# Will this change to a Trainium2 kernel pass its check?

The kernel runs 3 model parts in a row (f5, fnetb, gmlpl) on the 8 cores of one Trainium2 chip. It is written with Tile and Bass and kept as a source tree under src/, which a build step joins into one file. The check builds it, runs it in the instruction-level simulator with the race detector on, and compares the outputs with a reference. The source before the change passes.

## The change

~~~diff
--- a/src/f5/config.py
+++ b/src/f5/config.py
@@ -5,6 +5,6 @@
 EPS = 1e-6
 SCALE = 0.125
 PER_CORE = D // CORES
-WARM_MOD, WARM_ROPE, WARM_MIX, WARM_NORM, WARM_END = 60, 14, 30, 16, 12
+WARM_MOD, WARM_ROPE, WARM_MIX, WARM_NORM, WARM_END = 80, 14, 30, 16, 12
 WARM_TOP = 3
 
--- a/src/f5/front.py
+++ b/src/f5/front.py
@@ -13,25 +13,24 @@
     norms.append(first.tile(1))
     first.scale(0, norms[0])
     spread = rope.spread(nc, s, b)
+    norms.append(first.tile(2))
     first.scale(1, norms[1])
-    norms.append(first.tile(2))
-    first.scale(2, norms[2])
-    norms.append(first.tile(3))
-    first.scale(3, norms[3])
     free = rope.turn(nc, arena, s, b, consts, spread)
     cols.turn(nc, s, arena.bank16(2, cols.n), consts)
+    outs = [arena.bank(bank, 6, at=384) for bank in (0, 1)]
+    s.wait(nc.tensor, silu)
+    halves = [modulate.product(nc, s, b, outs[0], 0)]
+    norms.append(first.tile(3))
+    for a in (2, 3, 4):
+        first.scale(a, norms[a])
+        norms += [first.tile(a + 2)] if a < 4 else []
     first.turn(0, {2: cols.ready, 6: free[0], 7: free[1]})
     for a in (1, 2, 3):
         first.turn(a)
-    outs = [arena.bank(bank, 6, at=384) for bank in (6, 7)]
-    s.wait(nc.tensor, silu)
-    halves = [modulate.product(nc, s, b, outs[0], 0)]
-    norms += [first.tile(4), first.tile(5)]
-    first.scale(4, norms[4])
     halves.append(modulate.product(nc, s, b, outs[1], 1))
     own = modulate.own(nc, s, b, outs, halves, early.col("b_mod", 0, 6))
     first.scale(5, norms[5])
-    first.turn(4, {6: own, 7: own})
+    first.turn(4, {0: own})
     first.turn(5)
     consts.fill_rest(nc, s)
     s.keep(*b.w_mod.all(), b.silu[:, :], b.silu16[:, :], *b.x.all(), b.stats[:, :, :, :], b.mv[:, :, :], b.rstd[:, :, :], b.nbias[:, :, :],
~~~

## Review

The diff moves the modulate products in src/f5/front.py from banks 6 and 7 to banks 0 and 1, and the first of them ahead of the turns of first. This look reads the whole of src/f5/front.py before the change: what is first, who else takes banks, and what follows the changed hunk?

~~~text
$ cat -n src/f5/front.py | sed -n '1,60p'
1	from concourse import mybir
2	from src.f5 import modulate, rope
3	from src.f5.config import KT
4	from src.f5.ln1 import FirstNorm
5	ALU = mybir.AluOpType
6	def run(nc, arena, s, b, consts, early, cols):
7	    consts.fill(nc, s)
8	    early.turn(nc, s, arena.bank16(0, early.n), consts, consts.ready)
9	    s.wait(nc.gpsimd, consts.filled)
10	    first = FirstNorm(nc, arena, s, b, consts)
11	    norms = [first.tile(0)]
12	    silu = modulate.silu_cond(nc, s, b, early)
13	    norms.append(first.tile(1))
14	    first.scale(0, norms[0])
15	    spread = rope.spread(nc, s, b)
16	    first.scale(1, norms[1])
17	    norms.append(first.tile(2))
18	    first.scale(2, norms[2])
19	    norms.append(first.tile(3))
20	    first.scale(3, norms[3])
21	    free = rope.turn(nc, arena, s, b, consts, spread)
22	    cols.turn(nc, s, arena.bank16(2, cols.n), consts)
23	    first.turn(0, {2: cols.ready, 6: free[0], 7: free[1]})
24	    for a in (1, 2, 3):
25	        first.turn(a)
26	    outs = [arena.bank(bank, 6, at=384) for bank in (6, 7)]
27	    s.wait(nc.tensor, silu)
28	    halves = [modulate.product(nc, s, b, outs[0], 0)]
29	    norms += [first.tile(4), first.tile(5)]
30	    first.scale(4, norms[4])
31	    halves.append(modulate.product(nc, s, b, outs[1], 1))
32	    own = modulate.own(nc, s, b, outs, halves, early.col("b_mod", 0, 6))
33	    first.scale(5, norms[5])
34	    first.turn(4, {6: own, 7: own})
35	    first.turn(5)
36	    consts.fill_rest(nc, s)
37	    s.keep(*b.w_mod.all(), b.silu[:, :], b.silu16[:, :], *b.x.all(), b.stats[:, :, :, :], b.mv[:, :, :], b.rstd[:, :, :], b.nbias[:, :, :],
38	           b.cs[:, :, :, :], b.cos2[:, :, :], b.sin2[:, :, :], by="pe act dve pool")
39	    s.keep(*arena.banks(*range(8)), by="pe act dve")
~~~

src/f5/front.py lines 4 to 39 show first is a FirstNorm from src/f5/ln1.py, early.turn taking bank 0, cols.turn taking bank 2, and first.turn getting waits keyed by 2, 6 and 7. This look follows the import at line 4: which banks does FirstNorm.turn write for each a, and how are the keyed waits applied?

~~~text
$ cat -n src/f5/ln1.py | sed -n '1,70p'
1	from src.common.norm import Norm
2	from src.f5.config import EPS, KD, KT
3	BY_DVE = (5,)
4	class FirstNorm:
5	    def __init__(self, nc, arena, s, b, consts):
6	        self.nc, self.arena, self.s, self.b, self.consts = nc, arena, s, b, consts
7	        self.ready = [None] * KT
8	    def tile(self, a):
9	        nc, s, b = self.nc, self.s, self.b
10	        norm = Norm(nc, s, EPS, b.stats[:, a, :, :], b.mv[:, a, :], b.rstd[:, a, :], self.consts.minus_half[:, :])
11	        for j in range(2):
12	            norm.part(j, b.x[a][:, j * 512 : (j + 1) * 512])
13	        norm.finish()
14	        return norm
15	    def scale(self, a, norm):
16	        b = self.b
17	        if a in BY_DVE:
18	            self.ready[a] = norm.by_dve(b.x[a], b.x[a])
19	        else:
20	            norm.bias(b.nbias[:, a, :])
21	            self.ready[a] = norm.by_act(b.x[a], b.x[a], b.nbias[:, a, :])
22	    def turn(self, a, free={}):
23	        nc, s, b = self.nc, self.s, self.b
24	        s.wait(nc.tensor, self.ready[a])
25	        for k in range(KD):
26	            s.wait(nc.tensor, free.get(k))
27	            out = self.arena.bank16(k, 128, at=a * 128)
28	            last = nc.tensor.transpose(out, b.x[a][:, k * 128 : (k + 1) * 128], self.consts.eye)
29	        return s.up("pe", last)
~~~

The calls modulate.product and modulate.own in src/f5/front.py lines 28 to 32 are moved or given other banks by the diff. This look opens src/f5/modulate.py: which engine writes outs, what waits stand before the writes, and what own returns?

~~~text
$ cat -n src/f5/modulate.py | sed -n '1,60p'
1	from concourse import mybir
2	from src.f5.config import KD
3	ALU, ACTF = mybir.AluOpType, mybir.ActivationFunctionType
4	def silu_cond(nc, s, b, cols):
5	    cond = cols.col("cond", 0, KD)
6	    s.wait(nc.scalar, cols.ready)
7	    s.wait(nc.vector, s.up("act", nc.scalar.activation(b.silu[:, :], cond, ACTF.Tanh, scale=0.5)))
8	    s.wait(nc.vector, s.up("dve", nc.vector.tensor_scalar(b.silu[:, :], b.silu[:, :], 1.0, 0.5, ALU.add, ALU.mult)))
9	    return s.up("dve", nc.vector.tensor_tensor(b.silu16[:, :], b.silu[:, :], cond, ALU.mult))
10	def product(nc, s, b, out, half):
11	    first = half * KD // 2
12	    for j in range(6):
13	        for k in range(first, first + KD // 2):
14	            last = nc.tensor.matmul(out[:, j : j + 1], b.w_mod[k][:, j * 128 : (j + 1) * 128], b.silu16[:, k : k + 1], start=k == first, stop=k == first + KD // 2 - 1)
15	    return s.up("pe", last)
16	def own(nc, s, b, outs, marks, bias):
17	    s.wait(nc.vector, marks[0])
18	    s.wait(nc.vector, s.up("dve", nc.vector.tensor_tensor(b.mod_own[:, :], outs[0], bias, ALU.add)))
19	    s.wait(nc.vector, marks[1])
20	    return s.up("dve", nc.vector.tensor_tensor(b.mod_own[:, :], outs[1], b.mod_own[:, :], ALU.add), b.mod_own[:, :])
21	def flat(b):
22	    return b.mod[:, :, :].rearrange("p r c -> p (r c)")
23	def one_plus(nc, s, b):
24	    pair = b.mod[:, :, :].rearrange("p r c -> p (r c)").rearrange("p (m k) -> p m k", k=KD)
25	    for m in (1, 4):
26	        last = s.up("dve", nc.vector.tensor_scalar_add(pair[:, m, :], pair[:, m, :], 1.0))
27	    return last
28	def turn_gates(nc, s, b, consts, out):
29	    s.wait(nc.vector, s.up("pe", nc.tensor.transpose(out, flat(b), consts.eye32)))
30	    return s.up("dve", nc.vector.tensor_copy(b.modT[:, :], out), b.modT[:, :])
31	def gates(nc, b, scratch):
32	    nc.sync.dma_start(out=scratch[:, :], in_=b.modT[:, :])
33	    for i, m in enumerate((2, 5)):
34	        row = scratch[8 * m : 8 * m + 8, :].rearrange("k p -> (k p)")
35	        nc.sync.dma_start(out=b.gates[:, i, :], in_=row.partition_broadcast(b.gates.shape[0]))
~~~

The diff calls arena.bank with at=384 and src/f5/front.py line 8 calls arena.bank16. This look greps src/ for arena methods and the warming constant: where are bank, bank16 and banks defined, and who reads WARM_MOD?

~~~text
$ grep -rnE 'def bank|def banks|\.bank\(|\.bank16\(|\.banks\(|WARM_MOD|WARM_TOP|def warm|warm\(' src
src/gmlpl/total.py:7:            out = arena.bank(2 * u + h, 512, rows=16)
src/gmlpl/total.py:13:            out = arena.bank(2 * u + h, 512, rows=16)
src/gmlpl/total.py:19:    s.keep(g.bout[:, :], g.xcat[:, :], g.recv[0][:, :], g.recv[1][:, :], consts.all[:, :], consts.ones[:, :], *arena.banks(*range(4)), by="pe act dve")
src/gmlpl/tables.py:5:    own.turn(nc, s, arena.bank16(bank, own.n, at=512), consts)
src/gmlpl/tables.py:15:    out = arena.bank16(bank, KT * T)
src/gmlpl/tables.py:22:    s.keep(g.wp_rows[:, :, :], g.wp_turn[:, :, :], g.wpT[:, :, :], consts.index[:, :], consts.order[:, :], consts.all[:, :], *arena.banks(bank), by="pe dve pool")
src/gmlpl/project.py:10:                last = nc.tensor.transpose(arena.bank16(pair, 128, at=c * T + u * 128), g.xall[:, u, k * 128 : (k + 1) * 128], consts.eye)
src/gmlpl/project.py:13:            k, src = 2 * pair + c, arena.bank16(pair, T, at=c * T)
src/gmlpl/project.py:24:        out = arena.bank(4 + u, MINE)
src/gmlpl/project.py:37:        out = arena.bank(bank, T)
src/gmlpl/project.py:49:           consts.ones[:, :], *arena.banks(*range(8)), by="pe act dve")
src/gmlpl/gate.py:7:        out = arena.bank(1 + j, T)
src/gmlpl/gate.py:27:            last = nc.tensor.matmul(arena.bank(1 + j, T), g.vn[:, u, j * 128 : (j + 1) * 128], g.wpS[:, u, :], start=False, stop=u == 1)
src/gmlpl/gate.py:30:                marks.append(s.up("dve", nc.vector.tensor_tensor(g.prod[:, j, :], arena.bank(1 + j, T), g.uT[:, j, :], ALU.mult)))
src/gmlpl/gate.py:37:            out = arena.bank(4 + 2 * u + h, 512)
src/gmlpl/gate.py:47:    warm(nc, arena, consts, 4, WARM_STATS)
src/gmlpl/gate.py:50:           consts.all[:, :], consts.ones[:, :], *arena.banks(*range(8)), by="pe act dve")
src/schedule.py:10:from src.f5.config import BLOCK, D, WARM_END, WARM_MIX, WARM_MOD
src/schedule.py:83:            keep_warm(nc, arena, sections, consts, 7, WARM_MOD, cols=128, at=384)
src/schedule.py:102:        keep_warm(nc, arena, sections, consts, 4, WARM_MIX)
src/schedule.py:111:            keep_warm(nc, arena, sections, consts, 6, WARM_END)
src/schedule.py:125:                keep_warm(nc, arena, sections, consts, 2, FN_WARM_END)
src/schedule.py:138:                keep_warm(nc, arena, sections, consts, 6, WARM_SPREAD)
src/schedule.py:159:            keep_warm(nc, arena, sections, consts, 0, WARM_PARTS)
src/common/warm.py:1:def warm(nc, arena, consts, bank, n, cols=400, at=0):
src/common/warm.py:2:    out = arena.bank(bank, cols, at=at)
src/common/warm.py:6:def keep_warm(nc, arena, sections, consts, bank, n, **where):
src/common/warm.py:10:        s.up("pe", warm(nc, arena, consts, bank, n, **where))
src/common/warm.py:11:        s.keep(consts.all[:, :], *arena.banks(bank), by="pe")
src/common/warm.py:17:        self.last = warm(self.nc, self.arena, self.consts, self.bank, n or self.n)
src/common/warm.py:21:        self.s.keep(self.consts.all[:, :], *self.arena.banks(self.bank), by="pe")
src/common/arena.py:26:    def bank(self, b, cols=BANK, rows=128, at=0):
src/common/arena.py:29:    def bank16(self, b, cols=2 * BANK, rows=128, at=0):
src/common/arena.py:32:    def banks(self, *numbers):
src/fnetb/norm1.py:12:        out = arena.bank16(h, 3 * MINE)
src/fnetb/mix.py:7:        out = arena.bank(k, 2 * MINE)
src/fnetb/mix.py:23:        out = arena.bank(6 + h, HALF_D)
src/fnetb/layer.py:10:    warm(nc, arena, consts, 2, WARM_NORM)
src/fnetb/layer.py:15:           f.hT[:, :, :], cols.cols[:, :], consts.all[:, :], *arena.banks(*range(8)), by="pe act dve")
src/fnetb/tables.py:9:        out = arena.bank16(bank + part, 512)
(79 lines in all)
~~~

The grep shows src/common/arena.py line 26 defining bank and src/schedule.py line 83 using WARM_MOD on bank 7. FirstNorm.turn covers banks k below KD; product one now precedes turns 0 to 3 in bank 0. Where does arena.bank place its bytes against bank16?

~~~text
$ cat -n src/common/arena.py | sed -n '1,60p'
1	from concourse import mybir
2	F32, BF16 = mybir.dt.float32, mybir.dt.bfloat16
3	BANK = 512
4	def nbytes(shape, dtype):
5	    n = 4 if dtype == F32 else 2
6	    for s in shape[1:]:
7	        n *= s
8	    return (n + 31) // 32 * 32
9	class Region:
10	    def __init__(self, at, size):
11	        self.at, self.end, self.next = at, at + size, at
12	    def take(self, shape, dtype):
13	        at = self.next
14	        self.next += nbytes(shape, dtype)
15	        assert self.next <= self.end, f"region overflows by {self.next - self.end} bytes"
16	        return at
17	class Arena:
18	    def __init__(self, nc, size):
19	        self.nc = nc
20	        block = nc.alloc_sbuf_tensor("arena", [128, size], mybir.dt.uint8)
21	        self.base, self.size = nc.lookup_mloc(block).addr, size
22	        self.psum = [nc.alloc_psum_tensor(f"banks{i}", [128, 2 * BANK], F32) for i in range(4)]
23	    def place(self, name, at, shape, dtype=BF16):
24	        assert 0 <= at and at + nbytes(shape, dtype) <= self.size, (name, at)
25	        return self.nc.alloc_sbuf_tensor_at(name, list(shape), dtype, offset=self.base + at)
26	    def bank(self, b, cols=BANK, rows=128, at=0):
27	        at += (b % 2) * BANK
28	        return self.psum[b // 2][:rows, at : at + cols]
29	    def bank16(self, b, cols=2 * BANK, rows=128, at=0):
30	        at += (b % 2) * 2 * BANK
31	        return self.psum[b // 2][:, :].bitcast(BF16)[:rows, at : at + cols]
32	    def banks(self, *numbers):
33	        return [self.psum[i][:, :] for i in sorted({b // 2 for b in numbers})]
~~~

The grep shows src/schedule.py calling keep_warm with WARM_MOD at line 83. This look reads around it: where is front.run called, what are early and cols, and where does the longer warming run?

~~~text
$ cat -n src/schedule.py | sed -n '40,104p'
40	    return [(b.x_own[BLOCK * i : BLOCK * (i + 1), :], ins["f5_x"][bass.ds(me * BLOCK + 256 * (2 - i), BLOCK), :]) for i in range(3)]
41	def blocks_of(out, rows, n):
42	    return [(out[256 * (n - 1 - k) : 256 * (n - k), :].rearrange("(c i) d -> i c d", i=BLOCK), rows[BLOCK * k : BLOCK * (k + 1), :, :]) for k in range(n)]
43	def y0_stores(out, b, x):
44	    late = out[256:, 0:768].rearrange("(b c u p) d -> b u c p d", b=2, c=8, u=2)
45	    shared = [(late[1 - j // 2, j % 2], x[:, j, :]) for j in range(4)]
46	    return shared + [(out[0:256, 0:768].rearrange("(c i) d -> i c d", i=BLOCK), b.y0[:, :, :])] + blocks_of(out[:, 768:], b.y0_rest, 3)
47	def gmlp_loads(stream, g, own, ins, me):
48	    w = ins["gmlpl_w_in0"]
49	    for row in (g.bv, g.bpos, g.bout):
50	        stream.tc.nc.gpsimd.memset(row[:, :], 0.0)
51	    wp = ins["gmlpl_w_pos0"].rearrange("(c u q) t -> u c q t", c=8, u=2)
52	    bp = ins["gmlpl_b_pos0"].rearrange("(c u q) o -> o u c q", c=8, u=2)
53	    stream.together([(g.wp_rows[:, u, :], wp[u]) for u in range(2)])
54	    stream.load([(g.w_v[:, :, :], chunks(w[:, bass.ds(me * MINE + 3072, MINE)])), (g.w_u[:, :, :], chunks(w[:, bass.ds(me * MINE, MINE)]))])
55	    stream.load([(g.bv[0:1, :], ins["gmlpl_b_in0"][bass.ds(me * MINE + 3072, MINE)].unsqueeze(0))])
56	    stream.load([own.load("b_u", ins["gmlpl_b_in0"][bass.ds(me * MINE, MINE)])])
57	    stream.load([(dst[:, :], ins["gmlpl_" + n].partition_broadcast(128)) for n, dst in (("g_s0", g.gs), ("b_s0", g.bs))])
58	    stream.together([(g.bpos[0:1, u * 128 : (u + 1) * 128], bp[:, u]) for u in range(2)])
59	    stream.load([(g.w_out[:, :, :], chunks(ins["gmlpl_w_out0"])), (g.bout[0:1, :], ins["gmlpl_b_out0"].unsqueeze(0))])
60	def run(tc, ins, outs):
61	    nc = tc.nc
62	    ins = {k: v[(slice(None),) * len(v.shape)] for k, v in ins.items()}
63	    outs = [v[:, :] for v in outs]
64	    arena = Arena(nc, 206 * K)
65	    const = Region(*ZONES["const"])
66	    consts = Consts(arena, const)
67	    early = Columns(arena, const, "early", [("cond", 8), ("b_mod", 6)])
68	    parts = [("b_q", 1), ("b_k", 1), ("b_v", 1)] + [(f"{v}_a{i}", 6) for i in (0, 1) for v in "gb"]
69	    cols = Columns(arena, const, "vectors", parts + [("g_g", 8), ("g_b", 8), ("b_up", 16), ("b_up0", 12), ("b_up1", 12)])
70	    own = Columns(arena, const, "own", [("b_u", 3)])
71	    b = Buffers(arena, ZONES)
72	    f = FnetBuffers(arena, ZONES)
73	    g = GmlpBuffers(arena, ZONES, 36 * K)
74	    sections, stream = Sections(tc), Stream(tc)
75	    scratch = nc.dram_tensor("gate_rows", [48, 128], F32)
76	    weights = [loads.weights(f, ins, i) for i in range(2)]
77	    with tc.manual_schedule(engines=set(ORDERED)):
78	        first_loads(nc, stream, b, early, cols, consts, ins)
79	        with open_to(tc, b.mod[:, :, :]) as cc:
80	            with sections.open("front", "pe act dve pool") as s:
81	                front.run(nc, arena, s, b, consts, early, cols)
82	            gather_columns(cc, b.mod, b.mod_own)
83	            keep_warm(nc, arena, sections, consts, 7, WARM_MOD, cols=128, at=384)
84	        with open_to(tc, b.mixR[:, :, :]) as cc:
85	            stream.hold()
86	            stream.load(b.w_o.loads(ins["f5_w_o"]) + b.w_up.loads(ins["f5_w_up"]) + b.w_down.loads(ins["f5_w_down"]))
87	            with sections.open("project", "pe act dve pool") as s:
88	                project.run(nc, arena, s, b, cols, consts, stream)
89	            nc.gpsimd.memset(b.rows[:, :], 0.0)
90	            stream.together([(b.rows[0:1, n * D : (n + 1) * D], ins[w].unsqueeze(0)) for n, w in enumerate(("f5_b_o", "f5_b_down"))])
91	            modulate.gates(nc, b, scratch)
92	            me = nc.sync.partition_id()
93	            stream.together(own_rows(b, ins, me))
94	            with sections.open("attention", "pe act dve pool") as s:
95	                attention.attend(nc, arena, b, consts, cols, s, project.late)
96	            stream.together(loads.token_tables(f, ins, me, 2 * (me // 2) + (me + 1) % 2))
97	            stream.hold()
98	            stream.load(weights[0])
99	            scatter_columns(cc, b.mixR, b.mixT)
100	        with sections.open("permute", "pool") as s:
101	            tables.permute(nc, s, f)
102	        keep_warm(nc, arena, sections, consts, 4, WARM_MIX)
103	        with open_to(tc, f.x0[:, :, :], f.xp[64:, :], sems=2) as cc:
104	            with sections.open("tail", "pe act dve pool") as s:
~~~

The diff keeps rope.turn ahead of the first product, and front.py line 23 gives its results as the marks for banks 6 and 7. This look opens src/f5/rope.py, imported at front.py line 2: which banks does rope.turn write, who reads them, and does either meet banks 0 and 1?

~~~text
$ cat -n src/f5/rope.py | sed -n '1,60p'
1	from concourse import mybir
2	from src.f5.config import BLOCK, BLOCKS, E, KT, T
3	ALU, ACTF = mybir.AluOpType, mybir.ActivationFunctionType
4	HALF = T // 2
5	def by_position(x):
6	    return x.rearrange("p (c b i) -> p c b i", b=BLOCKS, i=BLOCK)
7	def by_row(x):
8	    return x.rearrange("p (b c i) -> p c b i", b=BLOCKS, i=BLOCK)
9	def spread(nc, s, b):
10	    marks = []
11	    for t, two in enumerate((b.cos2, b.sin2)):
12	        src = b.cs[:, t, :, :].unsqueeze(3).unsqueeze(2).broadcast_to([128, KT, 2, 32, 2])
13	        marks.append(s.up("pool", nc.gpsimd.tensor_copy(two[:, :, :].rearrange("p a (h i u) -> p a h i u", h=2, u=2), src)))
14	    return marks
15	def turn(nc, arena, s, b, consts, marks):
16	    free = []
17	    for t, (two, dst) in enumerate(((b.cos2, b.cosT), (b.sin2, b.sinT))):
18	        out = arena.bank16(6 + t, T)
19	        s.wait(nc.tensor, marks[t])
20	        for a in range(KT):
21	            last = nc.tensor.transpose(out[:, a * 128 : (a + 1) * 128], two[:, a, :], consts.eye)
22	        s.wait(nc.scalar, s.up("pe", last))
23	        free.append(s.up("act", nc.scalar.copy(by_position(dst[:, :]), by_row(out)), dst[:, :]))
24	    return free
~~~

front.py uses early.turn, early.n, early.col, cols.turn and the calls s.wait and s.keep, and the files it calls use s.up; none of their definitions is read yet. This look greps src/ for their definitions: in which files do the column turner, the semaphore helper and the loads of w_mod stand?

~~~text
$ grep -rnE 'def (up|wait|keep|turn|col|begin|hold)\(|^class |w_mod|silu16|early|self\.n\b' src
src/gmlpl/plan.py:3:class Buffers:
src/main.py:5:    spec = {"f5_w_mod": cols, "f5_b_mod": (EVERY,)}
src/schedule.py:26:def first_loads(nc, stream, b, early, cols, consts, ins):
src/schedule.py:31:    stream.load([*consts.early(nc), x[0], x[1]])
src/schedule.py:32:    stream.together([early.load("cond", ins["f5_cond"][0, :]), early.load("b_mod", ins["f5_b_mod"])], nc.scalar)
src/schedule.py:35:    w_mod = b.w_mod.loads(ins["f5_w_mod"])
src/schedule.py:36:    stream.load([w_mod[0], x[2], w_mod[1]])
src/schedule.py:67:    early = Columns(arena, const, "early", [("cond", 8), ("b_mod", 6)])
src/schedule.py:78:        first_loads(nc, stream, b, early, cols, consts, ins)
src/schedule.py:81:                front.run(nc, arena, s, b, consts, early, cols)
src/common/norm.py:3:class Norm:
src/common/warm.py:12:class Pulse:
src/common/warm.py:14:        self.nc, self.arena, self.s, self.consts, self.bank, self.n = nc, arena, s, consts, bank, n
src/common/warm.py:17:        self.last = warm(self.nc, self.arena, self.consts, self.bank, n or self.n)
src/common/section.py:3:class Section:
src/common/section.py:6:    def up(self, line, ins, *final):
src/common/section.py:14:    def wait(self, engine, *marks):
src/common/section.py:18:    def keep(self, *tensors, by):
src/common/section.py:27:class Sections:
src/common/arena.py:9:class Region:
src/common/arena.py:17:class Arena:
src/common/stream.py:2:class Stream:
src/common/stream.py:4:        self.tc, self.n = tc, 0
src/common/stream.py:10:            sem = self.ring[self.n % RING]
src/common/stream.py:11:            with self.tc.tile_critical(name=f"load_{self.n}", done={(sem, 16): [dst.tensor.ap()]}):
src/common/stream.py:13:            self.n += 1
src/common/stream.py:15:        sem = self.ring[self.n % RING]
src/common/stream.py:17:        with self.tc.tile_critical(name=f"load_{self.n}", done={(sem, 16 * len(loads)): list(whole.values())}):
src/common/stream.py:20:        self.n += 1
src/common/stream.py:24:    def hold(self, ahead=1):
src/common/consts.py:18:class Consts:
src/common/consts.py:33:    def early(self, nc):
src/common/columns.py:2:class Columns:
src/common/columns.py:7:        self.n = n
src/common/columns.py:13:    def turn(self, nc, s, out, consts, wait=None):
src/common/columns.py:15:        s.wait(nc.vector, s.up("pe", nc.tensor.transpose(out, self.rows[:, :], consts.eye[0 : self.n, 0 : self.n])))
src/common/columns.py:18:    def col(self, name, k=0, n=1):
src/common/pieces.py:3:class Rows:
src/common/pieces.py:15:class Cols:
src/fnetb/tables.py:7:def turn(nc, arena, s, f, consts, bank):
(59 lines in all)
~~~

arena.py lines 26 to 31 put at=384 fp32 at byte 1536 of a bank, past the 768 bf16 columns of the turns, so same bank but other bytes; rope.py line 18 uses banks 6 and 7. The grep points to src/common/section.py lines 3 to 27. How do up, wait and keep count and order accesses?

~~~text
$ cat -n src/common/section.py | sed -n '1,60p'
1	from contextlib import contextmanager
2	LINES = ("pe", "act", "dve", "pool", "dma")
3	class Section:
4	    def __init__(self, sems):
5	        self.sems, self.count, self.done, self.kept = sems, dict.fromkeys(sems, 0), {}, []
6	    def up(self, line, ins, *final):
7	        step = 16 if line == "dma" else 1
8	        self.count[line] += step
9	        ins.then_inc(self.sems[line], step)
10	        mark = (self.sems[line], self.count[line])
11	        if final:
12	            self.done.setdefault(mark, []).extend(final)
13	        return mark
14	    def wait(self, engine, *marks):
15	        for mark in marks:
16	            if mark is not None:
17	                engine.wait_ge(*mark)
18	    def keep(self, *tensors, by):
19	        self.kept.append((tensors, by))
20	    def close(self):
21	        for line, n in self.count.items():
22	            if n:
23	                self.done.setdefault((self.sems[line], n), [])
24	        for tensors, by in self.kept:
25	            for line in by.split():
26	                self.done[(self.sems[line], self.count[line])].extend(tensors)
27	class Sections:
28	    def __init__(self, tc):
29	        self.tc, self.turn = tc, dict.fromkeys(LINES, 0)
30	        self.sems = {line: [tc.alloc_semaphore(f"{line}_{i}") for i in range(2)] for line in LINES}
31	    @contextmanager
32	    def open(self, name, lines):
33	        sems = {}
34	        for line in lines.split():
35	            sems[line] = self.sems[line][self.turn[line] % 2]
36	            self.turn[line] += 1
37	        s = Section(sems)
38	        with self.tc.tile_critical(name=name, done=s.done):
39	            yield s
40	            s.close()
~~~

Still open: src/f5/front.py now lets PE turns 0 to 3 write bank 0 while DVE may read outs[0] there, with nothing ordering them past the mark of product one. This look greps docs/ on the chip: is PSUM shared by bank or by byte when one engine writes and another reads?

~~~text
$ grep -rnE '[Pp][Ss][Uu][Mm].*(bank|2 ?K|zero|same)|bank.*(race|collision|conflict|same|engine|start)|start=True|zero region' docs
(library or docs, not printed)
~~~

docs/trainium-docs/memories/02-psum.md line 11 and programming-models/02-tile.md line 303 tell that a PE write and a DVE read at once in the same bank and the same quadrant are a collision error, and section.py shows only explicit waits ordering them. This look greps lib/concourse: does the race detector treat PSUM accesses by bank?

~~~text
$ grep -rnE '(race|Race|collision|COLLISION|overlap).*(psum|PSUM|bank)|(psum|PSUM|bank).*(race|Race|collision|COLLISION)' lib/concourse
(library or docs, not printed)
~~~

The grep points to lib/concourse/race_detector.pyi line 48, which names the collision of PSUM accesses. This look reads the lines around it: which pairs on one bank does the detector report, is disjoint byte range an excuse, and does it go by ordering or by the time that happened in the run?

~~~text
$ cat -n lib/concourse/race_detector.pyi | sed -n '15,85p'
(library or docs, not printed)
~~~

The class at line 44 of lib/concourse/race_detector.pyi answers it: it stands for two engines in one 32-partition quadrant of one PSUM bank without an order between them, whether or not they share bytes. DVE reads outs[0] in bank 0 after the mark of product one, while PE turns 0 to 3 write bank 0 next. Norm, loads and columns were not opened and stay open. Does the check report this pair?

## Verdict

1. The change puts the two products in banks 0 and 1 instead of 6 and 7, issues the first before first.turn(0), delays some scales and raises WARM_MOD to 80.
2. Bytes: arena.py 26-31 puts outs at fp32 column 384, byte 384*4=1536. The turns (ln1.py 27) end at bf16 column 5*128+128=768, byte 768*2=1536. No byte is shared.
3. Bank order before: front.py 23-34 issued product one after turns 0 to 3; product two wrote bank 7 while own read bank 6; turn 4 waited for own in banks 6 and 7.
4. Bank order now: PE does product one in bank 0, then turns 0 to 3, whose k=0 transposes write bank 0. On DVE, own (modulate.py 17-18) waits for marks[0], the end of product one, then reads outs[0] in bank 0. That mark precedes the turns. Turns wait for ready[a] and for marks of cols and rope, not for own; {0: own} is passed to turn 4, after them. section.py 14-17 adds nothing else.
5. race_detector.pyi 44-49 names a report for two engines in one 32-partition quadrant of one bank that nothing orders, whether or not they share bytes; here both use all 128 partitions. This hazard weighs most and should fire.
6. Bank 1: its product follows turns 0 to 3, and turn 4 waits for own at k=0 first, so it is closed.
7. Open, less weighty: norm.py, columns.py (the early reader of bank 0) and stream.py were not read, so their waits and any blocking are unproven. WARM_MOD runs after the section (schedule.py 83) and likely changes time alone.

Forecast: data race.

## The check

~~~text
tile_stack_f5_fnetb_gmlpl.py: 40 modules, 1371 lines
E   concourse.bass_interp.WorkerRaceCondition: Worker process crashed during simulation: 1 (exit code 1), 2 (exit code 1), 3 (exit code 1), 4 (exit code 1), 5 (exit code 1), 6 (exit code 1), 7 (exit code 1), 8 (exit code 1)
E   Worker 1 raised bass_rust.PsumBankConflict: PSUM bank conflict (core 0): DVE READ(banks0) and the earlier PE WRITE(banks0) both use PSUM bank 0, partitions 0-31, and nothing orders them: the earlier instruction is PE instruction #63 and engine DVE is only synchronized with PE instructions through #38. Two engines may not access one 2048-byte PSUM bank within the same 32-partition quadrant at the same time, reads included and whether or not their bytes overlap (here partitions 0-127 on PE and 0-127 on DVE): the bank is one single-ported RAM per partition and the hardware does not arbitrate. On trn2 the NEFF runs to completion and NRT reports TRAINIUM_NC_ERROR_TYPE_PSUM_COLLISION (NRT_EXEC_COMPLETED_WITH_ERR, code 1004), a colliding read can return corrupted data and a colliding Activation or DVE write is mostly dropped; measured for every pairing of a PE write, an Activation read or write and a DVE read or write in one block, clean across quadrants and across banks. Order the two with a semaphore wait, or put them on different banks. (neuron-cc's scheduler fences such pairs, in a 
E   Prior Instruction I-490 :  PE Matmult wait:S[act_0]>=7 out=[dt.bfloat16@banks0_set+384:[[2048, 128], [1, 128]]] in=[dt.bfloat16@timed_kernel/tables_96_set:[[400, 128], [1, 128]], dt.bfloat16@timed_kernel/f5_x_1_122_set+1024:[[2048, 128], [1, 128]]] start_tensor_calc=True stop_tensor_calc=True is_transpose=True tile_size=(128, 128) tile_position=(0, 0)  layer=timed_kernel
E   Current Instruction I-523 : DVE TensorTensor wait:S[pe_0]>=5 out=[dt.float32@timed_kernel/f5_mod_own_157_set:[[6, 128], [1, 6]]] in=[dt.float32@banks0_set+384:[[1024, 128], [1, 6]], dt.float32@timed_kernel/early_cols_102_set+8:[[14, 128], [1, 6]]] op=AluOpType.add  update:S[dve_0]++1 layer=timed_kernel
E   Prior WRITE AP: PhysicalAccessPattern(ap=[[2048, 128], [1, 128]], offset=384, dtype=dt.bfloat16, dynamic_ap_info=None, memref='banks0', memsetref='banks0_set', shape_register=None, bass_ap=None)
E   Current READ AP: PhysicalAccessPattern(ap=[[1024, 128], [1, 6]], offset=384, dtype=dt.float32, dynamic_ap_info=None, memref='banks0', memsetref='banks0_set', shape_register=None, bass_ap=None)
E   Prior Instruction Traceback:
E     File "test_sim_stack_f5_fnetb_gmlpl.py", line 1161, in test_tile_stack_f5_fnetb_gmlpl
E       _rtest()
E     File "test_sim_stack_f5_fnetb_gmlpl.py", line 867, in test_tile_stack_f5_fnetb_gmlpl
E       _ret = tile_stack_f5_fnetb_gmlpl_kernel(tc, ins, outs)
E     File "src/main.py:15, in tile_stack_f5_fnetb_gmlpl_kernel
E       schedule__run(tc, ins, outs)
E     File "src/schedule.py:81, in schedule__run
E       f5_front__run(nc, arena, s, b, consts, early, cols)
E     File "src/f5/front.py:29, in f5_front__run
E       first.turn(a)
E     File "src/f5/ln1.py:28, in turn
E       last = nc.tensor.transpose(out, b.x[a][:, k * 128 : (k + 1) * 128], self.consts.eye)
E   Current Instruction Traceback:
E     File "test_sim_stack_f5_fnetb_gmlpl.py", line 1161, in test_tile_stack_f5_fnetb_gmlpl
E       _rtest()
E     File "test_sim_stack_f5_fnetb_gmlpl.py", line 867, in test_tile_stack_f5_fnetb_gmlpl
E       _ret = tile_stack_f5_fnetb_gmlpl_kernel(tc, ins, outs)
E     File "src/main.py:15, in tile_stack_f5_fnetb_gmlpl_kernel
E       schedule__run(tc, ins, outs)
E     File "src/schedule.py:81, in schedule__run
E       f5_front__run(nc, arena, s, b, consts, early, cols)
E     File "src/f5/front.py:31, in f5_front__run
E       own = f5_modulate__own(nc, s, b, outs, halves, early.col("b_mod", 0, 6))
E     File "src/f5/modulate.py:18, in f5_modulate__own
E       s.wait(nc.vector, s.up("dve", nc.vector.tensor_tensor(b.mod_own[:, :], outs[0], bias, f5_modulate__ALU.add)))
E   (The other workers' errors are in this exception's `raised`, and on stderr.)
1 failed
~~~

## Finding the cause

The check reports the pair: PE instruction 63, a transpose of b.x[3] into bank 0 (output offset 384 = 3*128), and the DVE add at src/f5/modulate.py line 18 are unordered. A cure may hold that add until marks[1], so this look follows FirstNorm to src/common/norm.py: what do DVE and ACT wait for there, and could that wait close a cycle?

~~~text
$ cat -n src/common/norm.py | sed -n '1,50p'
1	from concourse import mybir
2	ALU, ACTF = mybir.AluOpType, mybir.ActivationFunctionType
3	class Norm:
4	    def __init__(self, nc, s, eps, parts, mv, rstd, minus_half):
5	        self.nc, self.s, self.eps = nc, s, eps
6	        self.parts, self.mv, self.rstd, self.minus_half = parts, mv, rstd, minus_half
7	    def part(self, j, x):
8	        self.last = self.s.up("dve", self.nc.vector.bn_stats(out=self.parts[:, j, :], in_=x))
9	    def finish(self):
10	        nc, s, mv = self.nc, self.s, self.mv
11	        s.wait(nc.vector, self.last)
12	        s.wait(nc.vector, s.up("dve", nc.vector.bn_aggr(out=mv[:, 0:2], in_=self.parts)))
13	        s.wait(nc.gpsimd, s.up("dve", nc.vector.tensor_scalar_add(mv[:, 1:2], mv[:, 1:2], self.eps)))
14	        self.ready = s.up("pool", nc.gpsimd.tensor_tensor(self.rstd, mv[:, 1:2], self.minus_half, ALU.pow))
15	    def by_dve(self, out, x, mark=True):
16	        self.s.wait(self.nc.vector, self.ready)
17	        ins = self.nc.vector.tensor_scalar(out, x, self.mv[:, 0:1], self.rstd, ALU.subtract, ALU.mult)
18	        return self.s.up("dve", ins)
19	    def bias(self, out):
20	        self.s.wait(self.nc.vector, self.ready)
21	        self.biased = self.s.up("dve", self.nc.vector.tensor_scalar(out, self.mv[:, 0:1], -1.0, self.rstd, ALU.mult, ALU.mult))
22	    def by_act(self, out, x, bias):
23	        self.s.wait(self.nc.scalar, self.biased)
24	        return self.s.up("act", self.nc.scalar.activation(out, x, ACTF.Identity, bias=bias, scale=self.rstd))
~~~

norm.py lines 20 to 24 put the bias on DVE and the scaling on ACT, and by_act waits for the bias mark alone. Still open is the earlier reader of bank 0: how does src/common/columns.py copy it out, and does silu_cond's wait on cols.ready order product one after that copy?

~~~text
$ cat -n src/common/columns.py | sed -n '1,30p'
1	from src.common.arena import BF16, F32
2	class Columns:
3	    def __init__(self, arena, region, name, parts):
4	        self.first, n = {}, 0
5	        for part, rows in parts:
6	            self.first[part], n = n, n + rows
7	        self.n = n
8	        self.rows = arena.place(name + "_rows", region.take([128, 128], BF16), [n, 128], BF16)
9	        self.cols = arena.place(name + "_cols", region.take([128, n], F32), [128, n], F32)
10	    def load(self, name, vector):
11	        first, n = self.first[name], vector.shape[0] // 128
12	        return (self.rows[first : first + n, :], vector.rearrange("(k p) -> k p", p=128))
13	    def turn(self, nc, s, out, consts, wait=None):
14	        s.wait(nc.tensor, wait)
15	        s.wait(nc.vector, s.up("pe", nc.tensor.transpose(out, self.rows[:, :], consts.eye[0 : self.n, 0 : self.n])))
16	        self.ready = s.up("dve", nc.vector.tensor_copy(self.cols[:, :], out))
17	        s.keep(self.rows[:, :], self.cols[:, :], by=" ".join(line for line in s.sems if line in ("pe", "dve", "act")))
18	    def col(self, name, k=0, n=1):
19	        at = self.first[name] + k
20	        return self.cols[:, at : at + n]
~~~

columns.py lines 15 and 16 show the early copy out of bank 0 on DVE, ahead of the silu add on DVE in program order, so PE's wait for silu places product one after it. Norm waits on DVE come before own, except the one in by_dve for scale 5, which follows it. Does holding both adds of own for marks[1] cure the reported pair?

The message names the DVE add at src/f5/modulate.py line 18, reading outs[0] in PSUM bank 0, and PE instruction 63, a transpose from src/f5/ln1.py line 28 for a=3 at src/f5/front.py line 29. The add waits for PE count 5 alone, the mark of product one; DVE is then synchronized with PE through instruction 38. The change issues product one before turns 0 to 3 and places it in bank 0, which those turns write at k=0, so read and writes share a bank with nothing between them. Formerly product one followed the turns. Product two still follows them, so its mark, marks[1], covers product one and all four turns, and first.turn(4) at k=0 waits for own.

~~~diff
--- a/src/f5/modulate.py
+++ b/src/f5/modulate.py
@@ -14,9 +14,8 @@
             last = nc.tensor.matmul(out[:, j : j + 1], b.w_mod[k][:, j * 128 : (j + 1) * 128], b.silu16[:, k : k + 1], start=k == first, stop=k == first + KD // 2 - 1)
     return s.up("pe", last)
 def own(nc, s, b, outs, marks, bias):
-    s.wait(nc.vector, marks[0])
+    s.wait(nc.vector, marks[1])
     s.wait(nc.vector, s.up("dve", nc.vector.tensor_tensor(b.mod_own[:, :], outs[0], bias, ALU.add)))
-    s.wait(nc.vector, marks[1])
     return s.up("dve", nc.vector.tensor_tensor(b.mod_own[:, :], outs[1], b.mod_own[:, :], ALU.add), b.mod_own[:, :])
 def flat(b):
     return b.mod[:, :, :].rearrange("p r c -> p (r c)")
~~~

The check likely passes: both adds follow product two and hence turns 0 to 3, turn 4 waits for own before bank 0, and the DVE wait on marks[1] existed before, so no new cycle is likely. The values should be unchanged. Later sections were not read and are the remaining doubt.

~~~text
tile_stack_f5_fnetb_gmlpl.py: 40 modules, 1370 lines
Relative error of output 0 in the simulator: 2.490e-03
Relative error of output 1 in the simulator: 4.566e-03
Relative error of output 2 in the simulator: 6.131e-03
1 passed
~~~

The fix was run again with one part left out at a time (lines of the changed kernel):
- src/f5/modulate.py:17: needed; without it: E   concourse.bass_interp.WorkerRaceCondition: Worker process crashed during simulation: 1 (exit code 1), 2 (exit code 1), 3 (exit code 1), 4 (exit code 1), 5 (exit code 1), 6 (exit code 1), 7 (exit c
- src/f5/modulate.py:19: not needed, the check passes without it.

What is left of the fix, which passes:

~~~diff
--- a/src/f5/modulate.py
+++ b/src/f5/modulate.py
@@ -14,7 +14,7 @@
             last = nc.tensor.matmul(out[:, j : j + 1], b.w_mod[k][:, j * 128 : (j + 1) * 128], b.silu16[:, k : k + 1], start=k == first, stop=k == first + KD // 2 - 1)
     return s.up("pe", last)
 def own(nc, s, b, outs, marks, bias):
-    s.wait(nc.vector, marks[0])
+    s.wait(nc.vector, marks[1])
     s.wait(nc.vector, s.up("dve", nc.vector.tensor_tensor(b.mod_own[:, :], outs[0], bias, ALU.add)))
     s.wait(nc.vector, marks[1])
     return s.up("dve", nc.vector.tensor_tensor(b.mod_own[:, :], outs[1], b.mod_own[:, :], ALU.add), b.mod_own[:, :])
~~~

## Why

The change issues the first modulate.product before first.turn(0) and places it in PSUM bank 0, which the k=0 transposes of FirstNorm.turn (src/f5/ln1.py) also write. The first DVE add of own (src/f5/modulate.py line 18) waits for marks[0], now ahead of turns 0 to 3. The check raised PsumBankConflict between that add and PE instruction 63, a transpose of turn 3 (output offset 384), although their bytes differ. With marks[1] on modulate.py line 17 the check passed; without that replacement it failed again. The runs do not test the new bank and the earlier product separately. In the source before the change and in the version that passed, the PE mark awaited by own's first add came after turns 0 to 3; in the failing version it came before them.

Read before the verdict: src/f5/front.py:1-60, src/f5/ln1.py:1-70, src/f5/modulate.py:1-60, src/common/arena.py:1-60, src/schedule.py:40-104, src/f5/rope.py:1-60, src/common/section.py:1-60, lib/concourse/race_detector.pyi:15-85.
